# Will this change to a Trainium2 kernel pass its check?

The kernel runs 4 model parts in a row (lintf, samvit, mingru, tinystar) on the 8 cores of one Trainium2 chip. It is written with Tile and Bass and kept as a source tree under src/, which a build step joins into one file. The check builds it, runs it in the instruction-level simulator with the race detector on, and compares the outputs with a reference. The source before the change passes.

## The change

~~~diff
--- a/src/common/stream.py
+++ b/src/common/stream.py
@@ -1,7 +1,7 @@
 from src.common.isa import F32
 from src.common.lanes import Mark
 RING = 32
-IN_FLIGHT = 4_000_000
+IN_FLIGHT = 1_600_000
 class Batch:
     def __init__(self, name, loads, queue="sync"):
         self.name, self.loads, self.queue = name, loads, queue
--- a/src/mingru/loads.py
+++ b/src/mingru/loads.py
@@ -3,8 +3,8 @@
 def batches(p):
     i, t = (lambda n: p.ins["mingru_" + n]), p.t
     w = lambda name, src: Batch("m." + name, [(t("m." + name), tiled(i(src)))])
-    deep = lambda name, src, tiles: Batch("m." + name, pieces(t("m." + name), plain(i(src)), 0, tiles, 2))
+    deep = lambda name, src, last, first=0, part="": Batch("m." + name + part, pieces(t("m." + name), plain(i(src)), first, last, 2))
     vec = tall_loads([i("b_u"), i("b_f"), i("g_m")], t("m.tall")) + wide_loads([i("g_a")], t("m.wide")) + wide_loads([i("b_o")], t("m.rows"))
     gates = [w("wf", "w_f"), w("wu", "w_u"), w("wy", "w_y")]
-    return [Batch("m.vec", vec, "scalar")], gates, [deep("wo", "w_o", 8)], [deep("gate", "w_mgate", 4), deep("up", "w_mup", 4), deep("down", "w_mdown", 6)]
+    return [Batch("m.vec", vec, "scalar")], gates, [deep("wo", "w_o", 4, 0, "0"), deep("wo", "w_o", 8, 4, "1")], [deep("gate", "w_mgate", 4), deep("up", "w_mup", 4), deep("down", "w_mdown", 6)]
 
--- a/src/mingru/mlp.py
+++ b/src/mingru/mlp.py
@@ -18,7 +18,7 @@
     t, rows, bank = p.t, C.ROWS, p.bank[RESIDUAL]
     x1, h2T = rows_of(p, 0), t("m.h2")[:, 0, :]
     steps = [(r, t("m.gT")[:, r, :]) for r in range(8)]
-    m = turned_product(p, bank, t("m.wo"), steps, rows, 4, [trail.there, p.stream.mark("m.wo")], onto=True, pitch=C.BOTH)
+    m = turned_product(p, bank, t("m.wo"), steps, rows, 4, [trail.there, p.stream.mark("m.wo0", "m.wo1")], onto=True, pitch=C.BOTH)
     sq = p.act.after(m).activation(t("m.sq"), x1, FN.Square)
     spin(p, 5, 2)
     gain = t("m.cols")[:, C.GAIN_M : C.GAIN_M + 4]
--- a/src/schedule.py
+++ b/src/schedule.py
@@ -65,7 +65,7 @@
             p.stream.through("t.kn1", after=heads.here)
             s_mlp.early(p, mT)
             halves, tails = s_mlp.stage(p, heads, rest)
-            p.stream.through("m.wo", after=halves.here)
+            p.stream.through("m.wo1", after=halves.here)
             ready = m_windows.ahead(p)
             piece = m_windows.stage(p, folds, ready, halves.there, lambda: rest.down(0))
             rest.down(1)
--- a/src/tinystar/loads.py
+++ b/src/tinystar/loads.py
@@ -42,5 +42,5 @@
     values = cache(p, core, "v", t("t.vn"))
     new = [Batch("t.wk", [(t("t.wk")[:, :, 0, :], plain(i("w_k")))]), Batch("t.wv", [(t("t.wv"), plain(i("w_v")))])]
     return small, keys, values, [deep("wq", "w_q", 0, 4, "wq0"), deep("wq", "w_q", 4, 6, "wq1"), *new], [
-        deep("wo", "w_o", 0, 6), deep("up", "w_up", 0, 6), Batch("t.down", [(t("t.down"), plain(i("w_down")))])]
+        *[deep("wo", "w_o", k, k + 2, f"wo{k // 2}") for k in (0, 2, 4)], deep("up", "w_up", 0, 6), Batch("t.down", [(t("t.down"), plain(i("w_down")))])]
 
--- a/src/tinystar/mlp.py
+++ b/src/tinystar/mlp.py
@@ -10,7 +10,7 @@
 def project(p, mT):
     t, bank = p.t, p.bank[TURNED]
     product = view(bank, 6, B)
-    m = turned_product(p, bank, t("t.wo"), [(k, t("t.mT")[:, k, :]) for k in range(6)], B, 6, [mT, p.stream.mark("t.wo")])
+    m = turned_product(p, bank, t("t.wo"), [(k, t("t.mT")[:, k, :]) for k in range(6)], B, 6, [mT, p.stream.mark("t.wo0", "t.wo1", "t.wo2")])
     xb = p.dve.after(m, p.res).tensor_tensor(t("t.xb"), product, t("t.res"), ALU.add)
     bank.free = p.dve.tensor_tensor(t("t.cg"), product, t("t.res"), ALU.add)
     h2 = norm(p, t("t.h2T"), t("t.cg"), t("t.xb"), range(6), C.GAIN_M, C.BIAS_M, xb, bank.free)
~~~

## Review

The diff lowers IN_FLIGHT in src/common/stream.py from 4_000_000 to 1_600_000 and splits the batches m.wo and t.wo into parts. The first hunk lies in stream.py, so this read opens that file: how does IN_FLIGHT limit the loads, what does RING count, and how do mark and through treat batch names?

~~~text
$ cat -n src/common/stream.py | sed -n '1,75p'
1	from src.common.isa import F32
2	from src.common.lanes import Mark
3	RING = 32
4	IN_FLIGHT = 4_000_000
5	class Batch:
6	    def __init__(self, name, loads, queue="sync"):
7	        self.name, self.loads, self.queue = name, loads, queue
8	class Stream:
9	    def __init__(self, program):
10	        self.nc = program.nc
11	        self.ring = [program.tc.alloc_semaphore(f"load{i}") for i in range(RING)]
12	        self.order, self.issued, self.parked = [], 0, {}
13	        self.begin()
14	    def begin(self):
15	        self.count, self.live, self.done, self.flying = [0] * RING, {}, [], []
16	    def add(self, batches):
17	        self.order += batches
18	    def through(self, name, after=None):
19	        self.hold(after)
20	        while True:
21	            batch = self.order.pop(0)
22	            self.issue(batch)
23	            if batch.name == name:
24	                return
25	    def park(self, batches):
26	        self.parked |= {b.name: b for b in batches}
27	    def unpark(self, *names):
28	        for name in names:
29	            self.issue(self.parked.pop(name))
30	    def hold(self, mark):
31	        if mark is not None:
32	            self.nc.sync.wait_ge(mark.sem, mark.count)
33	    def issue(self, batch):
34	        self.live[batch.name] = self.load(batch.loads, getattr(self.nc, batch.queue))
35	    def load(self, loads, engine):
36	        slot = self.issued % RING
37	        self.issued += 1
38	        if self.count[slot]:
39	            engine.wait_ge(self.ring[slot], self.count[slot])
40	        self.count[slot] += 16 * len(loads)
41	        mark = Mark(self.ring[slot], self.count[slot])
42	        if engine is self.nc.sync:
43	            self.make_room(sum(size_of(dst) for dst, _ in loads), mark)
44	        for dst, src in loads:
45	            engine.dma_start(out=dst, in_=src).then_inc(self.ring[slot], 16)
46	        self.done += [(mark, dst) for dst, _ in loads]
47	        return mark
48	    def make_room(self, size, mark):
49	        while self.flying and sum(n for n, _ in self.flying) + size > IN_FLIGHT:
50	            _, oldest = self.flying.pop(0)
51	            self.nc.sync.wait_ge(oldest.sem, oldest.count)
52	        self.flying.append((size, mark))
53	    def mark(self, *names):
54	        return [self.live.get(n) for n in names]
55	    def finish(self, done):
56	        for mark, ap in self.done:
57	            t = ap.tensor
58	            done.setdefault((mark.sem, mark.count), []).append(t[tuple(slice(None) for _ in t.shape)])
59	def size_of(ap):
60	    n = 4 if ap.dtype == F32 else 2
61	    for k in ap.shape:
62	        n *= k
63	    return n
~~~

Lines 48-52 make the sync queue wait for its oldest load when the sum exceeds IN_FLIGHT, lines 36-41 reuse 32 semaphores round robin, and line 54 returns None for a name not yet issued. Hazards so far: a lost wait through None, a reused ring semaphore, a blocked sync queue. The diff's last hunk of schedule.py shows through("m.wo1"): what issue order, parking and holds does src/schedule.py set?

~~~text
$ cat -n src/schedule.py | sed -n '1,80p'
1	from contextlib import ExitStack
2	from src.common import consts, exchange, norm, outputs, slots, warm
3	from src.common.isa import ALU, FN
4	from src.common.program import Program
5	from src.lintf import attend as l_attend
6	from src.lintf import loads as l_loads
7	from src.lintf import mix as l_mix
8	from src.lintf import mlp as l_mlp
9	from src.lintf import plan as l_plan
10	from src.mingru import config as m_config
11	from src.mingru import loads as m_loads
12	from src.mingru import mlp as m_mlp
13	from src.mingru import plan as m_plan
14	from src.mingru import scan as m_scan
15	from src.mingru import windows as m_windows
16	from src.samvit import attend as s_attend
17	from src.samvit import loads as s_loads
18	from src.samvit import mlp as s_mlp
19	from src.samvit import plan as s_plan
20	from src.samvit import scores as s_scores
21	from src.tinystar import attend as t_attend
22	from src.tinystar import keys as t_keys
23	from src.tinystar import loads as t_loads
24	from src.tinystar import mlp as t_mlp
25	from src.tinystar import plan as t_plan
26	from src.tinystar import query as t_query
27	from src.tinystar import total as t_total
28	PLAN = [*consts.PLAN, *slots.PLAN, *l_plan.PLAN, *s_plan.PLAN, *m_plan.PLAN, *t_plan.PLAN]
29	def fill(p, core):
30	    s_small, s_weights = s_loads.batches(p, core)
31	    m_small, gates, m_wo, m_mlp_weights = m_loads.batches(p)
32	    t_small, keys, values, t_first, t_late = t_loads.batches(p, core)
33	    for small in (s_small, m_small, t_small):
34	        p.stream.park(small)
35	    for batches in (s_weights, gates, keys, m_wo, m_mlp_weights, t_first, values, t_late):
36	        p.stream.add(batches)
37	def run(tc, ins, outs):
38	    with ExitStack() as stack, tc.manual_schedule():
39	        p = Program(tc, ins, outs, PLAN, stack)
40	        t, nc = p.t, p.nc
41	        p.stream.add(l_loads.batches(p))
42	        side = nc.vector.snap(nc.vector.partition_id() // 4)
43	        p.gathered = slots.gathered(p)
44	        with p.section("stack"):
45	            p.stream.through("l.rows2")
46	            core = nc.sync.partition_id()
47	            fill(p, core)
48	            norm.roots(p)
49	            consts.make(p)
50	            nc.gpsimd.remote_dma_hostgen_rebase()
51	            k, mine = l_attend.stage(p)
52	            states = exchange.gather(p, "states", t("l.states"), t("l.mine").rearrange("p j f -> p (j f)"), mine)
53	            s_attend.empty(p)
54	            p.stream.unpark("s.vec", "s.rows")
55	            p.stream.through("l.down1", after=states.here)
56	            part, rest = l_mlp.stage(p, l_mix.stage(p, k, states), lambda: s_attend.ahead(p), lambda: s_attend.prepare(p))
57	            norm.roots(p)
58	            send = l_mlp.share(p, 0, side, part)
59	            (rows,) = exchange.swap(p, send)
60	            p.stream.through("s.up2", after=rows.here)
61	            qk, v = s_attend.stage(p, l_mlp.output(p, 0, [rows.there, send[-1]]))
62	            folds = m_windows.prepare(p)
63	            mT = s_scores.stage(p, qk, v)
64	            (heads,) = exchange.swap(p, ("heads", t("s.other"), t("s.mT").rearrange("p j r -> p (j r)"), mT))
65	            p.stream.through("t.kn1", after=heads.here)
66	            s_mlp.early(p, mT)
67	            halves, tails = s_mlp.stage(p, heads, rest)
68	            p.stream.through("m.wo", after=halves.here)
69	            ready = m_windows.ahead(p)
70	            piece = m_windows.stage(p, folds, ready, halves.there, lambda: rest.down(0))
71	            rest.down(1)
72	            p.act.engine.preload_act_table(FN.Silu)
73	            pieces = exchange.gather(p, "pieces", t("m.pieces"), t("m.piece").rearrange("p k r -> p (k r)"), piece)
74	            p.stream.through("m.up", after=pieces.here)
75	            y1 = m_windows.rows(p, tails.there)
76	            t_query.ahead(p)
77	            p.dve.after(p.stream.mark("t.vec")).tensor_scalar(t("t.eighth"), t("t.rows")[0:2, :], 0.125, None, ALU.mult)
78	            rest.down(2)
79	            t_keys.turn(p, range(0, 4), (6, 7))
80	            g = m_scan.stage(p, pieces, ready)
~~~

The names m.wo and t.wo are the ones the diff splits, and line 54 of src/common/stream.py returns None for a missing name while line 23 ends only on an equal name. Which places in src/ still use these names, or any mark, through, park, unpark or begin of the stream?

~~~text
$ grep -rnE 'm\.wo\b|t\.wo\b|\"wo|stream\.|\.live\b|IN_FLIGHT|\.ring\b|def pieces|def deep|deep =' src
src/tinystar/query.py:10:    m = columns(p, t("t.cols"), [(t("t.tall"), [tile(0)])], 3, p.stream.mark("t.vec"), p.act)
src/tinystar/query.py:16:    p.prepared = pool.after(p.stream.mark("t.pick")).tensor_copy(t("t.sel"), t("t.pick"))
src/tinystar/query.py:28:    p.doubled = p.dve.after(p.stream.mark("t.wk")).tensor_copy(t("t.wk")[:, :, 1, :], t("t.wk")[:, :, 0, :])
src/tinystar/query.py:31:        q = chain(p, qb.ap[:, j * B : j * B + B], cols_by(t("t.hT"), t("t.wq"), tile(j)), [hT, p.stream.mark("t.wq0", "t.wq1"), qb.free])
src/tinystar/query.py:52:    v = chain(p, vb.ap[:B, 0:64], steps, [hT, vb.free, p.stream.mark("t.wv")])
src/tinystar/query.py:68:    p.bank[bank].free = p.act.after(m, p.stream.mark("t.vn0", "t.vn1", "t.vn2")).copy(dst, src)
src/tinystar/mlp.py:13:    m = turned_product(p, bank, t("t.wo"), [(k, t("t.mT")[:, k, :]) for k in range(6)], B, 6, [mT, p.stream.mark("t.wo")])
src/tinystar/mlp.py:30:    hid = up_gelu(p, t("t.hid"), x, t("t.up"), t("t.cols"), C.BIAS_UP, (0, 1, 3), h2s.there, [p.stream.mark("t.up")] * 3, per_bank=1)
src/tinystar/mlp.py:33:        steps = [(t("t.hid")[:, j, :], t("t.down")[:, j, C.COLS[c]], hid[j], p.stream.mark("t.down")) for j in range(3)]
src/tinystar/plan.py:26:        ("t.wo", (128, 6, 768), BF16),
src/tinystar/loads.py:25:    def deep(name, src, first, last, to=None):
src/tinystar/loads.py:45:        deep("wo", "w_o", 0, 6), deep("up", "w_up", 0, 6), Batch("t.down", [(t("t.down"), plain(i("w_down")))])]
src/tinystar/attend.py:39:            lane = p.pe.after(m, p.stream.mark("t.vn0", "t.vn1", "t.vn2"), v if j == 5 else None, p.bank[MIX].free)
src/tinystar/keys.py:10:                lane = p.pe.after(ready, p.stream.mark(f"t.kn{b // 4}"), bank.free)
src/tinystar/keys.py:17:    landed = p.stream.mark(*[f"t.kn{m}" for m in range(seqs[0] // 4, seqs[-1] // 4 + 1)])
src/samvit/mlp.py:19:        chain(p, out, steps, [p.bank[2].free, p.bank[3].free, p.stream.mark("s.own")], part="first")
src/samvit/mlp.py:23:    return [chain(p, out, [(other[:, k, :], t("s.far")[:, k, C.COLS[c]]) for k in range(3)], [heads.there, p.stream.mark("s.far")], part="next") for c, out in enumerate(halves(p, RESIDUAL))]
src/samvit/mlp.py:47:    p.stream.unpark("m.vec", "t.vec")
src/samvit/mlp.py:51:    hid = up_gelu(p, t("s.hid"), t("s.h2T"), t("s.up"), t("s.cols"), C.BIAS_UP, (0, 1, 6, 7), h2, [p.stream.mark("s.up0", "s.up1", "s.up2")] * 3, units=hidden(12))
src/samvit/mlp.py:57:        steps += [(t("s.hid")[:, j, :], t("s.down")[:, j, C.COLS[c]], hid[j], p.stream.mark(f"s.down{j // 4}")) for j in range(12)]
src/samvit/attend.py:16:    columns(p, p.t("s.cols")[:, 0 : C.BIAS_UP], parts, 1, p.stream.mark("s.vec"), p.act)
src/samvit/attend.py:20:    p.dve.after(p.stream.mark("s.rows")).tensor_scalar(t("s.half")[:2, :], t("s.rows")[:2, :], 0.5, None, ALU.mult)
src/samvit/attend.py:24:    chain(p, bank.ap[:, 0:384], steps, [ready, bank.free, p.empty, p.stream.mark("s.hank")], part="first")
src/samvit/attend.py:48:        q = chain(p, qb.ap[:, 0:128], cols_by(t("s.hT"), t("s.wq"), s), [hT, p.stream.mark("s.wq"), qb.free])
src/samvit/attend.py:50:        k = chain(p, kb.ap[:, 0:128], cols_by(t("s.hT"), t("s.wk"), s), [p.stream.mark("s.wk"), kb.free])
src/samvit/attend.py:53:    v = chain(p, vb.ap[:, 0:384], rows_by(t("s.hT"), t("s.wv"), slice(0, 384)) + [bias_row(p, t("s.rows"), C.ROW_V, slice(0, 384), 128)], [p.stream.mark("s.wv", "s.rows"), vb.free])
src/schedule.py:34:        p.stream.park(small)
src/schedule.py:36:        p.stream.add(batches)
src/schedule.py:41:        p.stream.add(l_loads.batches(p))
src/schedule.py:45:            p.stream.through("l.rows2")
src/schedule.py:54:            p.stream.unpark("s.vec", "s.rows")
src/schedule.py:55:            p.stream.through("l.down1", after=states.here)
src/schedule.py:60:            p.stream.through("s.up2", after=rows.here)
src/schedule.py:65:            p.stream.through("t.kn1", after=heads.here)
src/schedule.py:68:            p.stream.through("m.wo", after=halves.here)
src/schedule.py:74:            p.stream.through("m.up", after=pieces.here)
src/schedule.py:77:            p.dve.after(p.stream.mark("t.vec")).tensor_scalar(t("t.eighth"), t("t.rows")[0:2, :], 0.125, None, ALU.mult)
src/schedule.py:83:            p.stream.through("m.down", after=trail.here)
src/common/stream.py:4:IN_FLIGHT = 4_000_000
src/common/stream.py:11:        self.ring = [program.tc.alloc_semaphore(f"load{i}") for i in range(RING)]
(76 lines in all)
~~~

Schedule lines 68 and 74 gate the loads on exchange marks, lines 33-36 fix the order, and line 13 of src/tinystar/mlp.py reads t.wo; the list of names stopped at 40 of 76 lines, so uses in src/mingru stay unlisted here. From line 80 of src/schedule.py on: which through call issues t.wo, and does it come before project in emission order?

~~~text
$ cat -n src/schedule.py | sed -n '80,125p'
80	            g = m_scan.stage(p, pieces, ready)
81	            norm.roots(p)
82	            trail = exchange.scatter(p, "trail", t("m.gT"), t("m.g"), g)
83	            p.stream.through("m.down", after=trail.here)
84	            m_mlp.early(p, y1)
85	            part = rest.down(3)
86	            t_keys.turn(p, range(4, 12), (3, 4, 2))
87	            t_query.empty(p)
88	            y2, q1 = m_mlp.stage(p, trail, lambda: l_mlp.share(p, 1, side, part))
89	            norm.roots(p)
90	            q, k, hT = t_query.stage(p, y2)
91	            outs = [(slots.by_fours(p.gathered[name]), lambda rank, name=name: t("m." + name)) for name in ("y1", "y2")]
92	            mT = t_attend.stage(p, q, k, hT, lambda: exchange.to_first(p, "y1y2", outs, [y1, m_mlp.output(p)]))
93	            h2 = t_mlp.project(p, mT)
94	            y0 = l_mlp.output(p, 1, q1)
95	            h2s = exchange.gather(p, "h2s", t("t.h2s"), t("t.h2T").rearrange("p k r -> p (k r)"), h2)
96	            own = lambda rank: t("l.y")[:, 1 - rank // 4, :]
97	            exchange.to_first(p, "y0", [(slots.by_rank(p.gathered["y0"]), own)], y0)
98	            for name in p.gathered:
99	                p.foreign.append((h2s.here.sem, h2s.here.count, p.gathered[name]))
100	            t_mlp.rows(p)
101	            warm.spin(p, 6, 2)
102	            part = t_mlp.stage(p, h2s)
103	            shares = exchange.scatter(p, "shares", t("t.shares"), t("t.part"), part, "R p (S c) -> S p R c")
104	            exchange.gather(p, "all", t("t.all"), t("t.y"), t_total.stage(p, shares))
105	        with tc.If(core == 0):
106	            outputs.copy(p, p.outs[1], p.gathered["y1"], 4)
107	            n = 8 * m_config.CRIT
108	            outputs.copy(p, p.outs[2][m_config.LENGTH - n :, :], p.gathered["y2"][:n, :], 3)
109	            outputs.copy(p, p.outs[2][: m_config.LENGTH - n, :], p.gathered["y2"][n:, :], 7)
110	            outputs.copy(p, p.outs[0], p.gathered["y0"], 8)
111	        nc.scalar.dma_start(out=p.outs[3], in_=t("t.all").rearrange("p s c -> p (s c)"))
~~~

Schedule lines 60, 68 and 74 pass rows.here, halves.here and pieces.here to through, whose hold makes the sync queue wait, and src/common/stream.py line 2 imports Mark from src/common/lanes.py, which decides how a list of marks turns into waits. When three marks or a None are passed to after, does each become a wait, or does some rule drop or merge marks?

~~~text
$ cat -n src/common/lanes.py | sed -n '1,75p'
1	EPOCH = [0]
2	class Mark:
3	    def __init__(self, sem, count):
4	        self.sem, self.count, self.epoch = sem, count, EPOCH[0]
5	class Quiet:
6	    def __init__(self, lane):
7	        self.lane = lane
8	    def __getattr__(self, op):
9	        return lambda *args, **how: self.lane.issue(op, False, args, how)
10	class Lane:
11	    def __init__(self, name, engine, sem):
12	        self.name, self.engine, self.sem = name, engine, sem
13	        self.quiet = Quiet(self)
14	        self.begin()
15	    def begin(self):
16	        self.count, self.covered, self.seen, self.touched = 0, True, {}, {}
17	    def after(self, *marks):
18	        for m in marks:
19	            if isinstance(m, (list, tuple)):
20	                self.after(*m)
21	            elif m is not None and m.epoch == EPOCH[0] and self.seen.get(id(m.sem), 0) < m.count:
22	                self.engine.wait_ge(m.sem, m.count)
23	                self.seen[id(m.sem)] = m.count
24	        return self
25	    def issue(self, op, marked, args, how):
26	        for a in (*args, *how.values()):
27	            tensor = getattr(a, "tensor", None)
28	            if tensor is not None and tensor.name not in self.touched:
29	                self.touched[tensor.name] = a
30	        inst = getattr(self.engine, op)(*args, **how)
31	        self.covered = marked
32	        if not marked:
33	            return None
34	        inst.then_inc(self.sem, 1)
35	        self.count += 1
36	        return Mark(self.sem, self.count)
37	    def __getattr__(self, op):
38	        return lambda *args, **how: self.issue(op, True, args, how)
~~~

The earlier list placed deep at src/tinystar/loads.py line 25 and the diff changes its last line there. Does deep accept the five arguments that the changed line passes?

~~~text
$ cat -n src/tinystar/loads.py | sed -n '1,48p'
1	import numpy as np
2	from concourse import bass
3	from src.common.stream import Batch
4	from src.common.vectors import pieces, plain, tall_loads
5	from src.tinystar import config as C
6	def cache(p, core, name, tile):
7	    src = p.ins[f"tinystar_{name}_past"].rearrange("(m s j) o n e -> m s j (o n) e", m=3, s=8)
8	    batches = []
9	    for m in range(3):
10	        mine = src[m, bass.ds(core, 1), :, :, :].rearrange("s j n e -> (s j) n e")
11	        rows, loads = slice(4 * m, 4 * m + 4), []
12	        for part, first, deep in ((tile[0:64, rows, :, :], 0, 6), (tile[64:128, rows, 0:5, :], 384, 5)):
13	            keys = mine[:, first : first + 64 * deep, :].rearrange("j (p t) e -> p j t e", t=deep)
14	            loads.append((part, keys))
15	        batches.append(Batch(f"t.{name}n{m}", loads))
16	    return batches
17	def selection():
18	    out = np.zeros((8, 12, 96), np.float32)
19	    for r in range(8):
20	        for i in range(12):
21	            out[r, i, 32 * (i // 4) + 4 * r + i % 4] = 1
22	    return out
23	def batches(p, core):
24	    i, t = (lambda n: p.ins["tinystar_" + n]), p.t
25	    def deep(name, src, first, last, to=None):
26	        return Batch(f"t.{to or name}", pieces(t("t." + name), plain(i(src)), first, last, 2))
27	    row = lambda n: i(n).rearrange("(a n) -> a n", a=1)
28	    table = p.nc.inline_tensor(selection(), name="row_selection")
29	    small = [
30	        Batch("t.vec", tall_loads([i(n) for n in C.TALL], t("t.tall")) + [
31	            (t("t.rows")[0:1, :], row("b_o")),
32	            (t("t.rows")[1:2, :], row("b_down")),
33	            (t("t.rows")[2:3, 0:64], row("b_k")),
34	            (t("t.rows")[2:3, 64:128], row("b_k")),
35	            (t("t.rows")[3:4, 0:64], row("b_v")),
36	        ], "scalar"),
37	    ]
38	    keys = [
39	        Batch("t.pick", [(t("t.pick"), table[bass.ds(core, 1), :, :].rearrange("a i n -> (a i) n"))]),
40	        *cache(p, core, "k", t("t.kn")),
41	    ]
42	    values = cache(p, core, "v", t("t.vn"))
43	    new = [Batch("t.wk", [(t("t.wk")[:, :, 0, :], plain(i("w_k")))]), Batch("t.wv", [(t("t.wv"), plain(i("w_v")))])]
44	    return small, keys, values, [deep("wq", "w_q", 0, 4, "wq0"), deep("wq", "w_q", 4, 6, "wq1"), *new], [
45	        deep("wo", "w_o", 0, 6), deep("up", "w_up", 0, 6), Batch("t.down", [(t("t.down"), plain(i("w_down")))])]
~~~

Lines 17-24 of src/common/lanes.py give a listed mark a wait_ge unless it is of another epoch or the lane has already waited for that count on its semaphore, and skip a None silently; in src/tinystar/loads.py deep takes the name as an optional fifth argument and fits the new call. Schedule lines 83-111 held no through for t.wo after m.down. From the diff's names: where is t.wo issued, and does any other line still use the old names or the finished list?

~~~text
$ grep -rnE 'through\(|unpark\(|[mt]\.wo\b|\.flying|finish\(|foreign|stream\.(done|begin|hold|issue|load)|def pieces|def (bare|plain|tiled)|alloc_semaphore' src
src/tinystar/mlp.py:13:    m = turned_product(p, bank, t("t.wo"), [(k, t("t.mT")[:, k, :]) for k in range(6)], B, 6, [mT, p.stream.mark("t.wo")])
src/tinystar/plan.py:26:        ("t.wo", (128, 6, 768), BF16),
src/samvit/mlp.py:47:    p.stream.unpark("m.vec", "t.vec")
src/schedule.py:45:            p.stream.through("l.rows2")
src/schedule.py:54:            p.stream.unpark("s.vec", "s.rows")
src/schedule.py:55:            p.stream.through("l.down1", after=states.here)
src/schedule.py:60:            p.stream.through("s.up2", after=rows.here)
src/schedule.py:65:            p.stream.through("t.kn1", after=heads.here)
src/schedule.py:68:            p.stream.through("m.wo", after=halves.here)
src/schedule.py:74:            p.stream.through("m.up", after=pieces.here)
src/schedule.py:83:            p.stream.through("m.down", after=trail.here)
src/schedule.py:99:                p.foreign.append((h2s.here.sem, h2s.here.count, p.gathered[name]))
src/common/stream.py:11:        self.ring = [program.tc.alloc_semaphore(f"load{i}") for i in range(RING)]
src/common/stream.py:15:        self.count, self.live, self.done, self.flying = [0] * RING, {}, [], []
src/common/stream.py:18:    def through(self, name, after=None):
src/common/stream.py:27:    def unpark(self, *names):
src/common/stream.py:49:        while self.flying and sum(n for n, _ in self.flying) + size > IN_FLIGHT:
src/common/stream.py:50:            _, oldest = self.flying.pop(0)
src/common/stream.py:52:        self.flying.append((size, mark))
src/common/stream.py:55:    def finish(self, done):
src/common/vectors.py:10:def tiled(src, joined=False):
src/common/vectors.py:14:def pieces(tile, src, first, last, step=1):
src/common/vectors.py:16:def plain(src):
src/common/exchange.py:11:    return [p.tc.alloc_semaphore(f"{name}_{end}", fresh=True) for end in ("in", "out")]
src/common/exchange.py:13:    p.foreign += [(arrived, n, dst), (sent, m, src)]
src/common/exchange.py:55:    p.foreign += [(ends[k][0], n, slots[k]) for k in range(2)] + [(sent, 16, mine)]
src/common/exchange.py:74:        p.foreign += [(arrived, len(pieces) * TO_FIRST, place(0)), (sent, len(pieces) * 16, mine(0))]
src/common/program.py:15:        self.lanes = {k: Lane(k, e, tc.alloc_semaphore("lane_" + k)) for k, e in engines.items()}
src/common/program.py:33:            self.stream.begin()
src/common/program.py:34:            self.foreign = []
src/common/program.py:36:            self.stream.finish(done)
src/common/program.py:37:            for sem, count, ap in self.foreign:
src/mingru/mlp.py:21:    m = turned_product(p, bank, t("m.wo"), steps, rows, 4, [trail.there, p.stream.mark("m.wo")], onto=True, pitch=C.BOTH)
src/mingru/mlp.py:28:    p.stream.through("t.wq1", after=far.here)
src/mingru/mlp.py:45:    p.stream.through("t.down", after=swapped.here)
src/mingru/plan.py:17:        ("m.wo", (128, 8, 512), BF16),
src/lintf/mlp.py:61:    p.stream.through("s.wk", after=here)
~~~

t.wo is issued by through("t.down") at src/mingru/mlp.py line 45, called at schedule line 88 before project at line 93, and only the two lines that the diff rewrites use the old mark names. That list shows finish called at src/common/program.py line 36. What does the section do with the done pairs, and are the semaphores or counts reset there?

~~~text
$ cat -n src/common/program.py | sed -n '1,62p'
1	from contextlib import contextmanager
2	from src.common.arena import Arena
3	from src.common.lanes import EPOCH, Lane
4	from src.common.stream import Stream
5	class Bank:
6	    def __init__(self, ap):
7	        self.ap, self.free = ap, None
8	class Program:
9	    def __init__(self, tc, ins, outs, plan, stack):
10	        self.tc, self.nc = tc, tc.nc
11	        nc = tc.nc
12	        self.ins = {k: v[tuple(slice(None) for _ in v.shape)] for k, v in ins.items()}
13	        self.outs = [v[:, :] for v in outs]
14	        engines = dict(pe=nc.tensor, act=nc.scalar, dve=nc.vector, pool=nc.gpsimd)
15	        self.lanes = {k: Lane(k, e, tc.alloc_semaphore("lane_" + k)) for k, e in engines.items()}
16	        self.pe, self.act, self.dve, self.pool = (self.lanes[k] for k in engines)
17	        self.arena = Arena(tc, plan, stack)
18	        self.pairs = self.arena.pairs
19	        self.bank = [Bank(self.pairs[i // 2][:, i % 2, :]) for i in range(8)]
20	        self.stream = Stream(self)
21	        self.entered = False
22	    def t(self, name):
23	        return self.arena.ap(name)
24	    @contextmanager
25	    def section(self, name):
26	        done = {}
27	        EPOCH[0] += 1
28	        with self.tc.tile_critical(name=name, done=done):
29	            for lane in self.lanes.values():
30	                lane.begin()
31	            for bank in self.bank:
32	                bank.free = None
33	            self.stream.begin()
34	            self.foreign = []
35	            yield
36	            self.stream.finish(done)
37	            for sem, count, ap in self.foreign:
38	                done.setdefault((sem, count), []).append(whole(ap))
39	            for lane in self.lanes.values():
40	                assert lane.covered, f"{name}: the last instructions of {lane.name} raise nothing"
41	                if lane.count:
42	                    done.setdefault((lane.sem, lane.count), []).extend(whole(a) for a in lane.touched.values())
43	def whole(ap):
44	    t = ap.tensor
45	    return t[tuple(slice(None) for _ in t.shape)]
~~~

Line 33 of src/common/program.py resets the counts at the section's start and line 36 hands every mark to done, so counts only grow inside one section. Still open: three extra batches shift the 32 ring slots of src/common/stream.py line 36. Which batches does the whole tree make, in what number, and how does pieces use first, last and step?

~~~text
$ grep -rnE 'Batch\(|deep\(|w\("|\bstep\b|return .*batch|batches = |return \[' src
src/tinystar/loads.py:8:    batches = []
src/tinystar/loads.py:15:        batches.append(Batch(f"t.{name}n{m}", loads))
src/tinystar/loads.py:16:    return batches
src/tinystar/loads.py:25:    def deep(name, src, first, last, to=None):
src/tinystar/loads.py:26:        return Batch(f"t.{to or name}", pieces(t("t." + name), plain(i(src)), first, last, 2))
src/tinystar/loads.py:30:        Batch("t.vec", tall_loads([i(n) for n in C.TALL], t("t.tall")) + [
src/tinystar/loads.py:31:            (t("t.rows")[0:1, :], row("b_o")),
src/tinystar/loads.py:32:            (t("t.rows")[1:2, :], row("b_down")),
src/tinystar/loads.py:33:            (t("t.rows")[2:3, 0:64], row("b_k")),
src/tinystar/loads.py:34:            (t("t.rows")[2:3, 64:128], row("b_k")),
src/tinystar/loads.py:35:            (t("t.rows")[3:4, 0:64], row("b_v")),
src/tinystar/loads.py:39:        Batch("t.pick", [(t("t.pick"), table[bass.ds(core, 1), :, :].rearrange("a i n -> (a i) n"))]),
src/tinystar/loads.py:43:    new = [Batch("t.wk", [(t("t.wk")[:, :, 0, :], plain(i("w_k")))]), Batch("t.wv", [(t("t.wv"), plain(i("w_v")))])]
src/tinystar/loads.py:44:    return small, keys, values, [deep("wq", "w_q", 0, 4, "wq0"), deep("wq", "w_q", 4, 6, "wq1"), *new], [
src/tinystar/loads.py:45:        deep("wo", "w_o", 0, 6), deep("up", "w_up", 0, 6), Batch("t.down", [(t("t.down"), plain(i("w_down")))])]
src/tinystar/residual.py:8:    return [p.pairs[PAIR][:rows, 0, :], p.pairs[PAIR][:rows, 1, 0:256]]
src/samvit/mlp.py:12:    return [p.pairs[pair][:, 0, :], p.pairs[pair][:, 1, 0:256]]
src/samvit/mlp.py:23:    return [chain(p, out, [(other[:, k, :], t("s.far")[:, k, C.COLS[c]]) for k in range(3)], [heads.there, p.stream.mark("s.far")], part="next") for c, out in enumerate(halves(p, RESIDUAL))]
src/samvit/loads.py:11:    w = lambda name, src: Batch("s." + name, list(zip((t("s." + name)[:, 0:4, :], t("s." + name)[:, 4:6, :]), tiled(i(src), joined=True))))
src/samvit/loads.py:13:        Batch("s.vec", wide_loads([i(n) for n in C.WIDE], t("s.wide")) + tall_loads([i(n) for n in C.TALL], t("s.tall")) + [column_load(i("b_up"), t("s.bup"))]),
src/samvit/loads.py:14:        Batch("s.rows", wide_loads([i(n) for n in C.ROWS], t("s.rows"))),
src/samvit/loads.py:17:        Batch("s.hank", [(t("s.hank")[0:32, :, :], bass.AP(i("pos_bias").tensor, 384, [[1, 32], [1023, 6], [1, 224]]))]),
src/samvit/loads.py:18:        w("wq", "w_q"),
src/samvit/loads.py:19:        w("wk", "w_k"),
src/samvit/loads.py:20:        w("wv", "w_v"),
src/samvit/loads.py:21:        Batch("s.own", pieces(t("s.own"), pick(half), 0, 3)),
src/samvit/loads.py:22:        Batch("s.far", pieces(t("s.far"), pick(1 - half), 0, 3)),
src/samvit/loads.py:23:        *[Batch(f"s.up{c}", pieces(t("s.up"), up, 2 * c, 2 * c + 2)) for c in range(3)],
src/samvit/loads.py:24:        *[Batch(f"s.down{c}", pieces(t("s.down"), down, 4 * c, 4 * c + 4, 2)) for c in range(3)],
src/samvit/attend.py:56:    return [q, k], v
src/common/mm.py:8:    return [(xT[:, k, :], w[:, k, cols]) for k in range(xT.shape[1])]
src/common/mm.py:10:    return [(w[:, k, cols], xT[:, k, :]) for k in range(xT.shape[1])]
src/common/norm.py:19:    return [mark, dve.after(m).tensor_scalar(negated[:rows, :], mean[:rows, 0:1], -1.0, None, ALU.mult)]
src/common/norm.py:28:    return [low, high]
src/common/stream.py:54:        return [self.live.get(n) for n in names]
src/common/vectors.py:2:def every(step, k, start=0):
src/common/vectors.py:3:    return slice(start + k, start + 128 * step, step)
src/common/vectors.py:9:    return [every(tiles, k) for k in range(tiles)]
src/common/vectors.py:12:        return [src[0:512, :].rearrange("(p k) n -> p k n", k=4), src[512:768, :].rearrange("(p k) n -> p k n", k=2)]
src/common/vectors.py:14:def pieces(tile, src, first, last, step=1):
(70 lines in all)
~~~

The last list stopped at 40 of 70 lines: it gave the samvit and tinystar batches, but neither the src/lintf batches nor the body of pieces, begun at src/common/vectors.py line 14. Both decide: which lines of pieces use first and last, and which l. batches come first and would share ring slots with the split ones?

~~~text
$ grep -rnE '\bl\.(up|down|rows|w|b|vec|tall|wide|mix|q|k|v)|"l\."|range\(first|first, last|, step\)|k : k \+|first :' src
src/tinystar/query.py:39:            dst, part = t("t.qq")[lo : lo + 64, :, first : first + 6], src[lo : lo + 64, :, :].rearrange("p k r -> p r k")
src/tinystar/loads.py:13:            keys = mine[:, first : first + 64 * deep, :].rearrange("j (p t) e -> p j t e", t=deep)
src/tinystar/loads.py:25:    def deep(name, src, first, last, to=None):
src/tinystar/loads.py:26:        return Batch(f"t.{to or name}", pieces(t("t." + name), plain(i(src)), first, last, 2))
src/schedule.py:45:            p.stream.through("l.rows2")
src/schedule.py:55:            p.stream.through("l.down1", after=states.here)
src/common/slots.py:6:    ("l.qfar", (128, 2, 512), BF16),
src/common/vectors.py:3:    return slice(start + k, start + 128 * step, step)
src/common/vectors.py:14:def pieces(tile, src, first, last, step=1):
src/common/vectors.py:15:    return [(tile[:, k : k + step, :], src[:, k : k + step, :]) for k in range(first, last, step)]
src/mingru/scan.py:18:    split = lambda x, first, n: x[:, first : first + 8 * n].rearrange("p (m s j) -> p s m j", s=8, j=4)
src/lintf/mix.py:14:        steps = cols_by(t("l.hT"), t("l.wq"), s) + [bias_col(p, t("l.rows"), C.ROW_Q, s, 128)]
src/lintf/mix.py:15:        m = chain(p, bank.ap[:, s], steps, p.stream.mark("l.wq"))
src/lintf/mix.py:16:    return elu1(p, t("l.qT").rearrange("p j r -> p (j r)"), bank, t("l.low"), t("l.exp"), m, k)
src/lintf/mix.py:19:    columns(p, t("l.cols")[:, C.NORM_M : C.BIAS_UP], [(t("l.wide_m"), FOUR)], 0, p.stream.mark("l.vec"), p.act)
src/lintf/mix.py:20:    p.act.copy(t("l.cols")[:, C.BIAS_UP : C.BIAS_UP + 8], t("l.bup"))
src/lintf/mix.py:21:    bias = bias_row(p, t("l.rows"), C.ROW_O, ALL, 128)
src/lintf/mix.py:22:    return chain(p, p.bank[RESIDUAL].ap, [(t("ident"), t("l.x")), bias], [p.bank[RESIDUAL].free, p.stream.mark("l.rows2")], part="first")
src/lintf/mix.py:35:            m = (lane if j == 3 else lane.quiet).matmul(out[:, j, :], t("l.qT")[lo : lo + 64, j, :], t("l.state")[lo : lo + 64, j, :], start=True, stop=True)
src/lintf/mix.py:41:    mixed = t("l.mix").rearrange("p (j a) f -> p a j f", a=2)
src/lintf/mix.py:44:    low, high = turn(p, t("l.mix").rearrange("p h f -> p (h f)"), (2, 3), (FOUR[0:2], FOUR[2:4]), d)
src/lintf/mix.py:58:    return chain(p, p.bank[RESIDUAL].ap, rows_by(p.t("l.mT"), p.t("l.wo"), ALL), [mT, p.stream.mark("l.wo")], part="next")
src/lintf/mlp.py:36:    landed = [p.stream.mark("l.up")] * 2
src/lintf/mlp.py:37:    hid = up_gelu(p, t("l.hid"), rows_of(p, 0), t("l.up"), t("l.cols"), C.BIAS_UP, (0, 1), there, landed, units=hidden(8))
src/lintf/mlp.py:38:    steps = [(t("l.hid")[:, j, :], t("l.down")[:, j, :], hid[j], p.stream.mark(f"l.down{j // 4}")) for j in range(8)]
src/lintf/mlp.py:46:        m = up(p, p.bank[bank], tiles, 128, rows_of(p, 1), p.t("l.up"), hidden(8), [self.there, p.stream.mark("l.up")])
src/lintf/mlp.py:54:        steps = [(p.t("l.rest")[:, j, :], p.t("l.down")[:, j, :], self.hid[j], p.stream.mark(f"l.down{j // 4}")) for j in tiles]
src/lintf/mlp.py:62:    m = chain(p, bank.ap, [bias_row(p, t("l.rows"), C.ROW_DOWN, ALL, 128)], bank.free, part="next")
src/lintf/mlp.py:72:    bank.free = p.dve.after(part, p.residual, p.empty).tensor_tensor(t("l.q")[:, slot, :], bank.ap, residual, ALU.add)
src/lintf/mlp.py:73:    return f"q{slot}", t("l.qfar")[:, slot, :], t("l.q")[:, slot, :], bank.free
src/lintf/mlp.py:76:    return p.dve.after(ready).tensor_tensor(t("l.y")[:, s, :], t("l.q")[:, s, :], t("l.qfar")[:, s, :], ALU.add)
src/lintf/plan.py:6:        ("l.wide_a", (2, 512), BF16),
src/lintf/plan.py:7:        ("l.wide_m", (2, 512), BF16),
src/lintf/plan.py:8:        ("l.bup", (128, 8), BF16),
src/lintf/plan.py:9:        ("l.rows", (5, 512), BF16),
src/lintf/plan.py:13:        ("l.wk", (128, 4, 512), BF16),
src/lintf/plan.py:14:        ("l.wv", (128, 4, 512), BF16),
src/lintf/plan.py:15:        ("l.wq", (128, 4, 512), BF16),
src/lintf/plan.py:16:        ("l.wo", (128, 4, 512), BF16),
src/lintf/plan.py:20:        ("l.up", (128, 4, 1024), BF16),
(63 lines in all)
~~~

Line 15 of src/common/vectors.py takes last as the range end, so the split m.wo pieces cover 0-8 and the t.wo pieces 0-6; the list was cut at 40 of 63 lines before any src/lintf/loads lines, so the l. batch count remains open. Through calls stand at src/mingru/mlp.py lines 28 and 45: what do far.here and swapped.here follow, relative to the m.wo and t.wo readers?

~~~text
$ cat -n src/mingru/mlp.py | sed -n '1,55p'
1	from src.common import exchange
2	from src.common.isa import ALU, FN
3	from src.common.mm import bias_col, chain
4	from src.common.thin import onto_tiles, rms_norm, rows_again, tile, turned_product, view
5	from src.common.turn import bf16
6	from src.common.warm import spin
7	from src.mingru import config as C
8	RESIDUAL = 7
9	RING = ((1, 2), (3, 4))
10	HALF = 3
11	def rows_of(p, who):
12	    return view(p.bank[RESIDUAL], 4, C.BOTH)[:, :, who * C.ROWS : (who + 1) * C.ROWS]
13	def early(p, y1):
14	    t, bank = p.t, p.bank[RESIDUAL]
15	    steps = [(k, *step) for k in range(4) for step in ((t("m.y1")[:, tile(k)], t("m.order")), bias_col(p, t("m.rows"), 0, tile(k), C.ROWS))]
16	    return onto_tiles(p, rows_of(p, 0), steps, [y1, bank.free])
17	def stage(p, trail, other):
18	    t, rows, bank = p.t, C.ROWS, p.bank[RESIDUAL]
19	    x1, h2T = rows_of(p, 0), t("m.h2")[:, 0, :]
20	    steps = [(r, t("m.gT")[:, r, :]) for r in range(8)]
21	    m = turned_product(p, bank, t("m.wo"), steps, rows, 4, [trail.there, p.stream.mark("m.wo")], onto=True, pitch=C.BOTH)
22	    sq = p.act.after(m).activation(t("m.sq"), x1, FN.Square)
23	    spin(p, 5, 2)
24	    gain = t("m.cols")[:, C.GAIN_M : C.GAIN_M + 4]
25	    h2 = rms_norm(p, h2T.rearrange("p (k r) -> p k r", k=4), x1, t("m.sq"), gain, (t("m.xg"), t("m.root")), C.EPS, p.bank[0], sq)
26	    p.act.engine.preload_act_table(FN.Silu)
27	    (far,) = exchange.swap(p, ("m_h2", t("m.h2")[:, 1, :], h2T, h2))
28	    p.stream.through("t.wq1", after=far.here)
29	    send = other()
30	    spin(p, 5, 3)
31	    hid, both = [], t("m.h2").rearrange("p s (k r) -> p s k r", k=4)
32	    for c, (gb, ub) in enumerate(RING):
33	        for b, w in ((gb, t("m.gate")), (ub, t("m.up"))):
34	            for n in range(HALF):
35	                cols = slice(n * C.BOTH, (n + 1) * C.BOTH)
36	                m = chain(p, p.bank[b].ap[:, cols], [(w[:, k, tile(HALF * c + n)], both[:, :, k, :]) for k in range(4)], [h2, far.there, p.stream.mark("m.gate", "m.up"), p.bank[b].free])
37	            if b == gb:
38	                g = p.act.after(m).activation(t("m.sg")[:, HALF * c : HALF * c + HALF, :], view(p.bank[gb], HALF, C.BOTH), FN.Silu)
39	        hid.append(p.dve.after(m, g).tensor_tensor(t("m.hid")[:, HALF * c : HALF * c + HALF, :], view(p.bank[ub], HALF, C.BOTH), t("m.sg")[:, HALF * c : HALF * c + HALF, :], ALU.mult))
40	        p.bank[gb].free, p.bank[ub].free = g, hid[-1]
41	    steps = [(j, t("m.hid")[:, j, :], hid[j // HALF], p.stream.mark("m.down")) for j in range(2 * HALF)]
42	    m = turned_product(p, bank, t("m.down"), steps, C.BOTH, 4, onto=True)
43	    share = p.dve.after(m).tensor_copy(t("m.pT"), rows_of(p, 1))
44	    swapped, later = exchange.swap(p, ("m_p", t("m.far"), t("m.pT").rearrange("p k r -> p (k r)"), share), send)
45	    p.stream.through("t.down", after=swapped.here)
46	    other = t("m.far").rearrange("p (k r) -> p k r", k=4)
47	    parts = [p.dve.after(swapped.there, share).tensor_tensor(t("m.yT")[:, :, s], x1[:, :, s], other[:, :, s], ALU.add) for s in (slice(0, C.CRIT), slice(C.CRIT, rows))]
48	    bank.free = p.turned = parts[1]
49	    return parts[0], [later.there, send[-1]]
50	def output(p):
51	    t, bank = p.t, p.bank[1]
52	    m = rows_again(p, bank, t("m.yT"), p.turned)
53	    bank.free = p.dve.after(m).tensor_copy(t("m.y2"), bf16(bank, C.ROWS)[:, 0:512])
54	    return bank.free
~~~

Line 21 of src/mingru/mlp.py waits for m.wo before far.here, and share at line 43, passed to the swap at line 44, reads a product that follows m.down; what here itself counts was not shown. The ring slots still need the first term: earlier uses name l. batches, so how many does src/lintf/loads.py make, in which order, and does l.rows2 come last?

~~~text
$ cat -n src/lintf/loads.py | sed -n '1,40p'
1	from src.common.stream import Batch
2	from src.common.vectors import column_load, pieces, tiled, wide_loads
3	from src.lintf import config as C
4	def batches(p):
5	    i, t = (lambda n: p.ins["lintf_" + n]), p.t
6	    w = lambda name, src: Batch("l." + name, [(t("l." + name), tiled(i(src)))])
7	    rows = wide_loads([i(n) for n in C.ROWS], t("l.rows"))
8	    out = [
9	        Batch("l.x", [(t("l.x"), i("x"))]),
10	        Batch("l.wide_a", wide_loads([i(n) for n in C.WIDE_A], t("l.wide_a")), "scalar"),
11	        Batch("l.row_k", rows[:1], "scalar"),
12	        Batch("l.rows", rows[1:3], "scalar"),
13	        w("wk", "w_k"),
14	        w("wv", "w_v"),
15	        w("wq", "w_q"),
16	        w("wo", "w_o"),
17	    ]
18	    vec = wide_loads([i(n) for n in C.WIDE_M], t("l.wide_m")) + [column_load(i("b_mup"), t("l.bup"))]
19	    out += [Batch("l.vec", vec), Batch("l.rows2", rows[3:])]
20	    out += [Batch("l.up", pieces(t("l.up"), tiled(i("w_mup")), 0, 4, 2))]
21	    out += [Batch(f"l.down{c}", pieces(t("l.down"), tiled(i("w_mdown")), 4 * c, 4 * c + 4, 4)) for c in range(2)]
22	    return out
~~~

The last lines showed 13 l. batches with l.rows2 tenth, followed by l.up, l.down0 and l.down1 only in the next through call. By the order in src/schedule.py, m.wo0 and m.wo1 take issue numbers 36 and 37, slots 4 and 5, formerly of l.wk and l.wv. The detector's rule for a reused semaphore and the definition of here in exchange.py were not read.

## Verdict

1. The change lowers IN_FLIGHT and splits m.wo in two and t.wo in three; sizes and destinations stay.
2. Coverage: src/common/vectors.py line 15 ends its range at last, so m.wo gets 0-4 and 4-8, t.wo 0-2, 2-4 and 4-6. Tiles are written in full.
3. Lost wait: src/common/lanes.py lines 17-24 skip None. Schedule line 68 now stops at m.wo1, after m.wo0; src/mingru/mlp.py line 45 issues the t.wo parts before schedule line 93 calls project. Both readers list the new marks, and each mark gets its own wait. Closed.
4. Overwrites: the sync holds on halves.here and swapped.here still precede the same loads. A smaller budget adds waits on older loads (src/common/stream.py lines 48-52) and removes none.
5. Deadlock: those waits name loads issued earlier on sync, with nothing later needed. Closed on these lines.
6. Ring: m.wo1 is issue 37, slot 5, after l.wv; later batches move by one, t.up and t.down by three, to 51 and 52, slots 19 and 20, after s.own and s.far. Line 39 waits for the old count first; src/samvit/mlp.py lines 19 and 23 wait for those marks stages earlier. The weightiest risk is the detector's view of reuse; its rule and the meaning of here were not read, so this is open but likely harmless.
7. The kernel likely passes.

Forecast: passes.

## The check

~~~text
tile_stack_lintf_samvit_mingru_tinystar.py: 46 modules, 1739 lines
Relative error of output 0 in the simulator: 3.418e-03
Relative error of output 1 in the simulator: 4.462e-03
Relative error of output 2 in the simulator: 5.450e-03
Relative error of output 3 in the simulator: 6.437e-03
1 passed
~~~

## What the pass rests on

The changed kernel passed, which does not tell which wait carried it. The split t.wo rests on three marks at src/tinystar/mlp.py line 13, but make_room may also make sync wait for old parts. To weigh which part has the mark as its own wait: which shapes do the tiles t.up and t.down, issued after t.wo2, have?

~~~text
$ grep -rnE '"t\.(wo|up|down|vn)"|HIDDEN|DMLP' src/tinystar
src/tinystar/query.py:67:    dst = p.t("t.vn")[64:65, seqs[0] : seqs[-1] + 1, 5, :]
src/tinystar/mlp.py:13:    m = turned_product(p, bank, t("t.wo"), [(k, t("t.mT")[:, k, :]) for k in range(6)], B, 6, [mT, p.stream.mark("t.wo0", "t.wo1", "t.wo2")])
src/tinystar/mlp.py:30:    hid = up_gelu(p, t("t.hid"), x, t("t.up"), t("t.cols"), C.BIAS_UP, (0, 1, 3), h2s.there, [p.stream.mark("t.up")] * 3, per_bank=1)
src/tinystar/mlp.py:33:        steps = [(t("t.hid")[:, j, :], t("t.down")[:, j, C.COLS[c]], hid[j], p.stream.mark("t.down")) for j in range(3)]
src/tinystar/plan.py:18:    *pack("w4", 9216, ("m_mlp", A), [("t.vn", (128, 12, 6, 64), BF16)]),
src/tinystar/plan.py:26:        ("t.wo", (128, 6, 768), BF16),
src/tinystar/plan.py:27:        ("t.up", (128, 6, 384), BF16),
src/tinystar/plan.py:28:        ("t.down", (128, 3, 768), BF16),
src/tinystar/loads.py:42:    values = cache(p, core, "v", t("t.vn"))
src/tinystar/loads.py:45:        *[deep("wo", "w_o", k, k + 2, f"wo{k // 2}") for k in (0, 2, 4)], deep("up", "w_up", 0, 6), Batch("t.down", [(t("t.down"), plain(i("w_down")))])]
src/tinystar/attend.py:41:            r = (lane if last else lane.quiet).matmul(out[rows, :], t("t.prT")[:n, g, j, rows], t("t.vn")[:n, b, j, :], start=g == 0 and j == 0, stop=j == 5, skip_group_check=True)
~~~

The plan gives t.wo (128, 6, 768), t.up (128, 6, 384) and t.down (128, 3, 768), all BF16. With wo2 a third of t.wo, the bytes of t.wo2, t.up and t.down are 393216 + 589824 + 589824 = 1572864, which is under 1600000, so make_room for t.down does not make sync wait for t.wo2. Does the third mark in project carry the order alone?

project reads rows k = 4 and 5 of t.wo, which the batch t.wo2 loads. The mark of t.wo2 makes the engine of turned_product wait for that load. The bytes of t.wo2, t.up and t.down fit together into IN_FLIGHT, so the sync queue has no wait for it in make_room, and no batch after t.wo2 reuses its slot 18 of the ring. Without the mark nothing likely orders the load before the read, so the race detector should report a RaceCondition on t.wo, although the load has likely landed in time.

~~~diff
--- a/src/tinystar/mlp.py
+++ b/src/tinystar/mlp.py
@@ -10,7 +10,7 @@
 def project(p, mT):
     t, bank = p.t, p.bank[TURNED]
     product = view(bank, 6, B)
-    m = turned_product(p, bank, t("t.wo"), [(k, t("t.mT")[:, k, :]) for k in range(6)], B, 6, [mT, p.stream.mark("t.wo0", "t.wo1", "t.wo2")])
+    m = turned_product(p, bank, t("t.wo"), [(k, t("t.mT")[:, k, :]) for k in range(6)], B, 6, [mT, p.stream.mark("t.wo0", "t.wo1")])
     xb = p.dve.after(m, p.res).tensor_tensor(t("t.xb"), product, t("t.res"), ALU.add)
     bank.free = p.dve.tensor_tensor(t("t.cg"), product, t("t.res"), ALU.add)
     h2 = norm(p, t("t.h2T"), t("t.cg"), t("t.xb"), range(6), C.GAIN_M, C.BIAS_M, xb, bank.free)
~~~

The check should fail with a data race: a RaceCondition between the load of the last third of t.wo and the matrix product in project that reads it. The build should pass, and likely no deadlock appears.

~~~text
tile_stack_lintf_samvit_mingru_tinystar.py: 46 modules, 1739 lines
E   concourse.bass_interp.WorkerRaceCondition: Worker process crashed during simulation: 1 (exit code 1), 2 (exit code 1), 3 (exit code 1), 4 (exit code 1), 5 (exit code 1), 6 (exit code 1), 7 (exit code 1), 8 (exit code 1)
E   Worker 1 raised bass_rust.RaceCondition: Single-core race (core 0)
E   READ(timed_kernel/t.wo_160) without proper synchronization with prior op WRITE(timed_kernel/t.wo_160) that updates load18 to 48, but this READ only waited on load18 >= 32. The prior op is SDMA packets on HWDGE queue of SP (qSPDynamicHW) engines 0,1,2,3,4,5,6,7,8,9,10,11,12,13,14,15 (#83 on engine 0).
E   Prior Instruction I-3925 :  SP DMACopy wait:S[load14]>=48 out=[dt.bfloat16@timed_kernel/t.wo_160_set+3072:[[4608, 128], [768, 2], [1, 768]]] in=[dt.bfloat16@tinystar_w_o_set+393216:[[768, 128], [98304, 2], [1, 768]]] queue=qSPDynamicHW mode=Copy oob_is_err=True cce_op=AluOpType.bypass single_packet=False ant_dge_precooked=True  update:S[load18]+=16 layer=timed_kernel
E   Current Instruction I-5228 :  PE Matmult out=[dt.float32@pair0_set+512:[[1024, 128], [1, 12]]] in=[dt.bfloat16@timed_kernel/t.mT_5198_set+48:[[72, 128], [1, 12]], dt.bfloat16@timed_kernel/t.wo_160_set+3072:[[4608, 128], [1, 128]]] start_tensor_calc=False stop_tensor_calc=False tile_size=(128, 128) tile_position=(0, 0)  layer=timed_kernel
E   Prior WRITE AP: PhysicalAccessPattern(ap=[[4608, 128], [768, 2], [1, 768]], offset=3072, dtype=dt.bfloat16, dynamic_ap_info=None, memref='timed_kernel/t.wo_160', memsetref='timed_kernel/t.wo_160_set', shape_register=None, bass_ap=None)
E   Current READ AP: PhysicalAccessPattern(ap=[[4608, 128], [1, 128]], offset=3072, dtype=dt.bfloat16, dynamic_ap_info=None, memref='timed_kernel/t.wo_160', memsetref='timed_kernel/t.wo_160_set', shape_register=None, bass_ap=None)
E   Shadow view of prior WRITE:1159
E   Shadow view of current READ:1611
E   Prior Instruction Traceback:
E     File "test_sim_stack_lintf_samvit_mingru_tinystar.py", line 1161, in test_tile_stack_lintf_samvit_mingru_tinystar
E       _rtest()
E     File "test_sim_stack_lintf_samvit_mingru_tinystar.py", line 867, in test_tile_stack_lintf_samvit_mingru_tinystar
E       _ret = tile_stack_lintf_samvit_mingru_tinystar_kernel(tc, ins, outs)
E     File "src/main.py:18, in tile_stack_lintf_samvit_mingru_tinystar_kernel
E       schedule__run(tc, ins, outs)
E     File "src/schedule.py:88, in schedule__run
E       y2, q1 = mingru_mlp__stage(p, trail, lambda: lintf_mlp__share(p, 1, side, part))
E     File "src/mingru/mlp.py:45, in mingru_mlp__stage
E       p.stream.through("t.down", after=swapped.here)
E     File "src/common/stream.py:22, in through
E       self.issue(batch)
E     File "src/common/stream.py:34, in issue
E       self.live[batch.name] = self.load(batch.loads, getattr(self.nc, batch.queue))
E     File "src/common/stream.py:45, in load
E       engine.dma_start(out=dst, in_=src).then_inc(self.ring[slot], 16)
E   Current Instruction Traceback:
E     File "test_sim_stack_lintf_samvit_mingru_tinystar.py", line 1161, in test_tile_stack_lintf_samvit_mingru_tinystar
E       _rtest()
E     File "test_sim_stack_lintf_samvit_mingru_tinystar.py", line 867, in test_tile_stack_lintf_samvit_mingru_tinystar
E       _ret = tile_stack_lintf_samvit_mingru_tinystar_kernel(tc, ins, outs)
E     File "src/main.py:18, in tile_stack_lintf_samvit_mingru_tinystar_kernel
E       schedule__run(tc, ins, outs)
E     File "src/schedule.py:93, in schedule__run
E       h2 = tinystar_mlp__project(p, mT)
E     File "src/tinystar/mlp.py:13, in tinystar_mlp__project
E       m = common_thin__turned_product(p, bank, t("t.wo"), [(k, t("t.mT")[:, k, :]) for k in range(6)], tinystar_residual__B, 6, [mT, p.stream.mark("t.wo0", "t.wo1")])
E     File "src/common/thin.py:15, in common_thin__turned_product
E       m = (lane if last else lane.quiet).matmul(
E     File "src/common/lanes.py:9, in <lambda>
...
E     File "src/common/lanes.py:30, in issue
E       inst = getattr(self.engine, op)(*args, **how)
E   caused by RuntimeError: in instruction I-5228: OpDebugInfo(OpDebugInfoData { op_name: None, tensorizer_id: None, filename: Some("tile_stack_lintf_samvit_mingru_tinystar.py"), lineno: Some(94), bass_funcname: Some("common_lanes__Lane.issue"), kernel_name: Some("test_tile_stack_lintf_samvit_mingru_tinystar:timed_kernel"), 
E   (The other workers' errors are in this exception's `raised`, and on stderr.)
1 failed
~~~

## Why

The change splits the load of t.wo into the batches t.wo0, t.wo1 and t.wo2, and in src/tinystar/mlp.py line 13 project passes all three marks to turned_product; Lane.after in src/common/lanes.py turns a mark of the current epoch that its lane has not yet covered into a wait. The changed kernel passed. With the mark of t.wo2 left out, worker 1 raised RaceCondition: a PE Matmult read t.wo having waited only for load18 >= 32, while the load on the SP queue raises load18 to 48. The runs isolate this mark alone; the marks of t.wo0 and t.wo1, the m.wo split, the lower IN_FLIGHT and the shifted ring slots were not tested one by one.

In these runs, project's read of t.wo held when it was given the marks of every batch that loads the tile, and failed when that of t.wo2 was left out.

Read before the verdict: src/common/stream.py:1-75, src/schedule.py:1-80, src/schedule.py:80-125, src/common/lanes.py:1-75, src/tinystar/loads.py:1-48, src/common/program.py:1-62, src/mingru/mlp.py:1-55, src/lintf/loads.py:1-40.
